# Will this change to a Trainium2 kernel pass its check?

The kernel runs 3 model parts in a row (tinystar, lstm, stablelm) on the 8 cores of one Trainium2 chip. It is written with Tile and Bass and kept as a source tree under src/, which a build step joins into one file. The check builds it, runs it in the instruction-level simulator with the race detector on, and compares the outputs with a reference. The source before the change passes.

## The change

~~~diff
--- a/src/tinystar/ffn.py
+++ b/src/tinystar/ffn.py
@@ -4,7 +4,7 @@
 from src.common.warm import warm
 from src.tinystar.config import B_M, B_UP, BLOCKS, D, EPS, G_M, KT, PARTS, UT
 from src.tinystar.project import normed
-GROUPS = ((0, 0, 4), (0, 4, 5), (0, 8, 0), (1, 0, 1), (1, 4, 4), (1, 8, 5))
+UP_BANKS = (4, 5, 0, 1, 4, 5)
 def chain(s, out, lhs, weights, part, ready, stop):
     n = 6 * len(weights)
     for k in range(n):
@@ -37,31 +37,25 @@
     norm.finish_stats(s, p, EPS)
     s.pe.wait(s.dve, s.dve.n)
     awake(3)
-def up(s, arena, p, l, weights):
-    nc, groups, counts = s.lanes.nc, [], {}
-    for g, (side, first, bank) in enumerate(GROUPS):
-        if g >= 4:
-            s.pe.wait(s.act, groups[g - 4])
-        ht = (p.ht, p.htx[l])[side]
-        for i in range(4):
-            t = first + i
-            w = weights[t // 6][:, :, t % 6::6]
+def up(s, arena, p, l, weights, side, counts):
+    nc, ht = s.lanes.nc, (p.ht, p.htx[l])[side]
+    for g, bank in enumerate(UP_BANKS[3 * side:3 * side + 3]):
+        if side and g:
+            s.pe.wait(s.act, counts[0, 4 * g - 1])
+        for t in range(4 * g, 4 * g + 4):
+            i, w = t % 4, weights[t // 6][:, :, t % 6::6]
             for k in range(KT):
                 last = nc.tensor.matmul(arena.bank(bank)[:, i * P:(i + 1) * P], lhsT=w[:, k, :], rhs=ht[:, k, :], start=k == 0, stop=k == KT - 1)
         n = s.pe.mark(last)
-        if side:
-            if first:
-                p.slots.free(s, weights[first // 4 - 1])
-            else:
-                arrived = n
+        first = n if g == 0 else first
+        if side and g:
+            p.slots.free(s, weights[g - 1])
         s.act.wait(s.pe, n)
-        for i in range(4):
-            t = first + i
-            n = s.act.mark(nc.scalar.activation(p.hid[:, side, t, :], arena.bank(bank)[:, i * P:(i + 1) * P], Act.Gelu_apprx_tanh,
-                                                bias=p.vec[l][:, B_UP + t:B_UP + t + 1]))
-            counts[side, t] = n
-        groups.append(n)
-    return counts, arrived
+        for t in range(4 * g, 4 * g + 4):
+            i = t % 4
+            counts[side, t] = s.act.mark(nc.scalar.activation(p.hid[:, side, t, :], arena.bank(bank)[:, i * P:(i + 1) * P], Act.Gelu_apprx_tanh,
+                                                              bias=p.vec[l][:, B_UP + t:B_UP + t + 1]))
+    return first
 def others(s, arena, p, weights, counts):
     for h, (cols, lane) in enumerate(zip(PARTS, (s.act, s.dve))):
         out = arena.bank(6 + h)[:, 0:cols.stop - cols.start]
@@ -92,9 +86,11 @@
     with Section(lanes, f"up{l}") as s:
         if beside:
             beside(s)
-        counts, arrived = up(s, arena, p, l, ups)
+        counts = {}
+        up(s, arena, p, l, ups, 0, counts)
+        own(s, arena, c, p, l, p.hid[:, 0], downs, D, 1, lambda k: s.pe.wait(s.act, counts[0, k]), False)
+        arrived = up(s, arena, p, l, ups, 1, counts)
         s.hand(s.act, p.hid)
-        own(s, arena, c, p, l, p.hid[:, 0], downs, D, 1, lambda k: s.pe.wait(s.act, counts[0, k]), False)
         others(s, arena, p, downs, counts)
         s.done(s.pe, p.ht, p.htx[l], *downs, p.hid, p.rows[l], c.ones, *pairs)
         s.done(s.act, p.vec[l], pairs[0], pairs[2], pairs[3])
--- a/src/tinystar/project.py
+++ b/src/tinystar/project.py
@@ -1,6 +1,7 @@
 from src.common import norm
 from src.common.order import Section
 from src.common.types import P, Act, Alu
+from src.common.warm import warm
 from src.tinystar.config import B_A, B_KV, B_Q, E, G_A, HEADS, KT, PARTS, PER, ROWS, SCALE
 def normed(s, arena, c, p, l, gain, bias):
     vec = p.vec[l]
@@ -45,7 +46,6 @@
             s.give(2 + n, lane)
             s.done(lane, arena.pairs[1 + n // 2])
         counts.append(ready)
-    p.slots.free(s, w)
     s.done(s.pe, p.ht, *arena.pairs[1:])
     s.done(s.dve, p.qt, p.vec[l])
     s.done(s.act, p.qt, p.vec[l])
@@ -57,7 +57,10 @@
         s.done(s.dve, p.mv, p.xn, *p.x)
         keys_values(s, arena, p, l, tiles)
         s.done(s.pe, p.xn, c.ident)
-        counts = queries(s, arena, p, l, p.slots.take(), tiles)
+        w = p.slots.take()
+        counts = queries(s, arena, p, l, w, tiles)
+        warm(s, arena, 0, c.ident[:], w[:, 0, 0:512], 7)
+        p.slots.free(s, w)
         c.table(s, Act.Exp)
         s.sp.wait(s.pe, counts[2])
         stream.pump(s, loads)
--- a/src/tinystar/start.py
+++ b/src/tinystar/start.py
@@ -1,6 +1,7 @@
 from src.common import moves, norm
 from src.common.order import Section
 from src.common.types import F32, P, Alu
+from src.common.warm import warm
 from src.tinystar import load
 from src.tinystar.config import E, EPS, NEG, PARTS, ROWS
 def gaps(nc, gap):
@@ -34,6 +35,9 @@
         stream.pump(s, 2)
         c.load_core(s)
         rows_beyond(s, p)
+        s.pe.wait(s.dve, s.dve.n - 2)
+        warm(s, arena, 0, c.ident[E:P, :], p.qt[E:P, 0, :], 8)
+        s.done(s.pe, p.qt)
         norm.stats(s, [p.tokens[:, part] for part in PARTS], p, EPS)
         for part, x in zip(PARTS, p.x):
             moves.copy(s, s.act, x[:], p.tokens[:, part])
~~~

## Review

The diff adds calls to warm in src/tinystar/project.py and src/tinystar/start.py and moves the free of the query weights after the call. This look at src/tinystar/project.py, the second file of the diff, asks which banks and waits surround queries and where w is last used.

~~~text
$ cat -n src/tinystar/project.py | sed -n '1,75p'
1	from src.common import norm
2	from src.common.order import Section
3	from src.common.types import P, Act, Alu
4	from src.tinystar.config import B_A, B_KV, B_Q, E, G_A, HEADS, KT, PARTS, PER, ROWS, SCALE
5	def normed(s, arena, c, p, l, gain, bias):
6	    vec = p.vec[l]
7	    ready = max(norm.centre(s, p.xn[:, part], x[:], p) for part, x in zip(PARTS, p.x))
8	    tiles = []
9	    for h, (lane, ks) in enumerate(((s.dve, range(4)), (s.act, range(4, KT)))):
10	        ps = arena.bank16(6 + h)
11	        n = norm.turn(s, c, 6 + h, ps, [p.xn[:, k::KT] for k in ks], ready)
12	        lane.wait(s.pe, n)
13	        for i, k in enumerate(ks):
14	            out = norm.scale(s, lane, p.ht[:, k, :], ps[:, i * P:(i + 1) * P], vec[:, gain + k:gain + k + 1], vec[:, bias + k:bias + k + 1])
15	            tiles.append((lane, out))
16	    return tiles
17	def chain(s, out, weights, p, tiles):
18	    for k in range(KT):
19	        s.pe.wait(*tiles[k])
20	        last = s.lanes.nc.tensor.matmul(out, lhsT=weights(k), rhs=p.ht[:, k, :], start=k == 0, stop=k == KT - 1)
21	    return s.pe.mark(last)
22	def keys_values(s, arena, p, l, tiles):
23	    out = arena.bank(0)[:, 0:P]
24	    n = chain(s, out, lambda k: p.wkv[l][:, k, :], p, tiles)
25	    s.dve.wait(s.pe, n)
26	    s.dve.mark(s.lanes.nc.vector.tensor_scalar(p.kv[:], out, p.vec[l][:, B_KV:B_KV + 1], None, Alu.add))
27	    s.hand(s.dve, p.kv)
28	    s.done(s.dve, arena.pairs[0])
29	    s.done(s.pe, p.wkv[l], arena.pairs[0])
30	def queries(s, arena, p, l, w, tiles):
31	    nc, counts = s.lanes.nc, []
32	    for n in range(HEADS // 2):
33	        out = arena.bank(2 + n)[:, 0:P]
34	        s.claim(s.pe, 2 + n)
35	        ready = chain(s, out, lambda k: w[:, k, n * P:(n + 1) * P], p, tiles)
36	        for half, lane in enumerate((s.act, s.dve)):
37	            h, rows = 2 * n + half, slice(half * E, (half + 1) * E)
38	            dst = p.qt[0:E, h // PER, :].rearrange("p (m h i) -> p m h i", h=PER, i=ROWS)[:, :, h % PER, :]
39	            src, bias = out[rows].rearrange("p (m i) -> p m i", i=ROWS), p.vec[l][rows, B_Q + h:B_Q + h + 1]
40	            lane.wait(s.pe, ready)
41	            if half:
42	                lane.mark(nc.vector.tensor_scalar(dst, src, SCALE, bias, Alu.mult, Alu.add))
43	            else:
44	                lane.mark(nc.scalar.activation(dst, src, Act.Identity, bias=bias, scale=SCALE))
45	            s.give(2 + n, lane)
46	            s.done(lane, arena.pairs[1 + n // 2])
47	        counts.append(ready)
48	    p.slots.free(s, w)
49	    s.done(s.pe, p.ht, *arena.pairs[1:])
50	    s.done(s.dve, p.qt, p.vec[l])
51	    s.done(s.act, p.qt, p.vec[l])
52	    return counts
53	def run(lanes, arena, c, p, l, stream, loads):
54	    norm.power(lanes, c, p)
55	    with Section(lanes, f"project{l}") as s:
56	        tiles = normed(s, arena, c, p, l, G_A, B_A)
57	        s.done(s.dve, p.mv, p.xn, *p.x)
58	        keys_values(s, arena, p, l, tiles)
59	        s.done(s.pe, p.xn, c.ident)
60	        counts = queries(s, arena, p, l, p.slots.take(), tiles)
61	        c.table(s, Act.Exp)
62	        s.sp.wait(s.pe, counts[2])
63	        stream.pump(s, loads)
64	        s.done(s.dve, p.ht, p.rstd)
65	        s.done(s.act, p.ht)
~~~

The lines show keys_values putting its result in bank 0 (line 23), read by s.dve at line 26, and queries freeing w at line 48 after chains in banks 2 + n. The diff now calls warm with argument 0 after queries, so bank 0 may be overwritten before line 26 has read it. From the import in the diff, this look at src/common/warm.py asks what warm writes and whether it waits or claims.

~~~text
$ cat -n src/common/warm.py | sed -n '1,30p'
1	def warm(s, arena, bank, lhs, rhs, n):
2	    s.claim(s.pe, bank)
3	    for _ in range(n):
4	        last = s.lanes.nc.tensor.matmul(arena.bank(bank), lhsT=lhs, rhs=rhs, start=True, stop=True)
5	    if n:
6	        s.pe.mark(last)
7	        s.done(s.pe, arena.pairs[bank // 2])
~~~

Warm claims the bank on s.pe (line 2), then writes the whole arena.bank(bank) and marks done on the pair. In keys_values line 28 calls s.done for the pair, with no s.give(0, ...) as queries has at line 45. From the import of Section in src/tinystar/project.py, this look at src/common/order.py asks what claim, give, done, hand and wait do.

~~~text
$ cat -n src/common/order.py | sed -n '1,80p'
1	class Lane:
2	    def __init__(self, engine, sem):
3	        self.engine, self.sem, self.n, self.seen = engine, sem, 0, {}
4	    def mark(self, inst, by=1):
5	        inst.then_inc(self.sem, by)
6	        self.n += by
7	        return self.n
8	    def wait(self, other, n):
9	        if n > self.seen.get(other, 0):
10	            self.engine.wait_ge(other.sem, n)
11	            self.seen[other] = n
12	    def wait_self(self):
13	        self.wait(self, self.n)
14	class Lanes:
15	    def __init__(self, tc, dmas):
16	        nc = tc.nc
17	        self.tc, self.nc = tc, nc
18	        self.spare = [tc.alloc_semaphore(f"dma{i}") for i in range(dmas)]
19	        self.pe = Lane(nc.tensor, tc.alloc_semaphore("lane_pe"))
20	        self.act = Lane(nc.scalar, tc.alloc_semaphore("lane_act"))
21	        self.dve = Lane(nc.vector, tc.alloc_semaphore("lane_dve"))
22	        self.pool = Lane(nc.gpsimd, tc.alloc_semaphore("lane_pool"))
23	        self.sp = Lane(nc.sync, None)
24	        self.dmas = []
25	    def dma(self):
26	        lane = Lane(None, self.spare.pop(0))
27	        self.dmas.append(lane)
28	        return lane
29	class Section:
30	    def __init__(self, lanes, name):
31	        self.lanes, self.name, self.keys, self.credits, self.arrivals = lanes, name, {}, {}, {}
32	        self.ends, self.hands, self.banks = {}, [], {}
33	        self.pe, self.act, self.dve, self.pool, self.sp = lanes.pe, lanes.act, lanes.dve, lanes.pool, lanes.sp
34	    def _all(self):
35	        return [self.pe, self.act, self.dve, self.pool, self.sp, *self.lanes.dmas]
36	    def __enter__(self):
37	        for lane in self._all():
38	            lane.n, lane.seen = 0, {}
39	        self.guard = self.lanes.tc.tile_critical(name=self.name, done=self.keys)
40	        self.guard.__enter__()
41	        return self
42	    def done(self, lane, *tensors):
43	        self.banks.update({(lane, t.name): (lane.n, t) for t in tensors if t.name.startswith("banks")})
44	        self.ends.setdefault(lane, {}).update((t.name, t) for t in tensors if not t.name.startswith("banks"))
45	    def hand(self, lane, *tensors, skip=0):
46	        self.hands.append((lane, lane.n + skip, tensors))
47	    def alone(self, c, lane, *tensors):
48	        self.hand(lane, *tensors)
49	        lane.mark(lane.engine.copy(c.spark[:], c.minus_half[:]) if lane is self.act else lane.engine.engine_nop())
50	    def early(self, lane, *tensors):
51	        lane.engine.clobber_nop([lane.engine.lower_ap(t[:]) for t in tensors])
52	    def give(self, what, lane, n=None):
53	        self.credits.setdefault(what, []).append((lane, lane.n if n is None else n))
54	    def claim(self, lane, *what):
55	        for one in what:
56	            for other, n in self.credits.pop(one, ()):
57	                lane.wait(other, n)
58	    def arrived(self, lane, tensor):
59	        for dma, n in self.arrivals.get(tensor.name, ()):
60	            lane.wait(dma, n)
61	    def load(self, lane, out, in_, *tensors, engine=None, run=None):
62	        cap = {"max_dma_last_dim": run} if run else {}
63	        n = lane.mark((engine or self.lanes.nc.sync).dma_start(out=out, in_=in_, **cap), 16)
64	        if tensors:
65	            self.done(lane, *tensors)
66	        return n
67	    def __exit__(self, *args):
68	        if args[0] is None:
69	            for (lane, _), (n, bank) in self.banks.items():
70	                self.keys.setdefault((lane.sem, n), []).append(bank[:])
71	            for lane, n, tensors in self.hands:
72	                self.keys.setdefault((lane.sem, min(n, lane.n)), []).extend(t[:] for t in tensors)
73	            for lane in self._all():
74	                if lane.n:
75	                    self.keys.setdefault((lane.sem, lane.n), []).extend(t[:] for t in self.ends.get(lane, {}).values())
76	        return self.guard.__exit__(*args)
~~~

Claim waits only on credits that give stored in the same Section (lines 52 to 57), so a claim of bank 0 without a credit waits for nothing: hazard one, bank 0 against src/tinystar/project.py line 26. Hazard two is the new s.pe.wait on s.dve.n - 2 and the reads of c.ident and p.qt rows E to P. From its hunk, this look at src/tinystar/start.py asks which s.dve marks write p.qt.

~~~text
$ cat -n src/tinystar/start.py | sed -n '1,60p'
1	from src.common import moves, norm
2	from src.common.order import Section
3	from src.common.types import F32, P, Alu
4	from src.tinystar import load
5	from src.tinystar.config import E, EPS, NEG, PARTS, ROWS
6	def gaps(nc, gap):
7	    for g in range(P // ROWS):
8	        nc.gpsimd.iota(gap[ROWS * g:ROWS * (g + 1), :], [[-128, 2], [-1, 8], [-8, 16]], base=0, channel_multiplier=8,
9	                       allow_small_or_imprecise_dtypes=True)
10	def rows_beyond(s, p):
11	    nc = s.lanes.nc
12	    s.dve.mark(nc.vector.memset(p.qt[E:P, :, :], 0.0))
13	    s.dve.mark(nc.vector.memset(p.kt[E:P, :, :], 1.0))
14	    s.dve.mark(nc.vector.memset(p.vt[:, :, E:], 1.0))
15	    s.done(s.dve, p.qt, p.kt, p.vt)
16	def masks(s, arena, c, p, gap):
17	    nc = s.lanes.nc
18	    s.dve.mark(nc.vector.tensor_scalar(gap[:], gap[:], c.core[:, 0:1], 0.0, Alu.add, Alu.is_ge))
19	    s.dve.wait_self()
20	    n = s.dve.mark(nc.vector.tensor_scalar(p.mask[:], gap[:], 1.0, -NEG, Alu.subtract, Alu.mult))
21	    s.pe.wait(s.dve, n)
22	    ps = arena.bank16(6)[:, 0:2 * P]
23	    n = moves.turn(s, c, ps, [p.mask[:, j * P:(j + 1) * P] for j in range(2)])
24	    moves.copy_after(s, s.act, p.maskt[:].rearrange("p j n -> p (j n)"), ps, (s.pe, n))
25	    s.done(s.dve, gap, p.mask, c.core)
26	    s.done(s.act, p.maskt, arena.pairs[3])
27	    s.done(s.pe, arena.pairs[3])
28	def run(lanes, arena, c, p, stream, ins, vectors):
29	    nc = lanes.nc
30	    gap = arena.region("act", skip=36 * 1024).take("gap", [P, 2 * P], F32)
31	    gaps(nc, gap)
32	    with Section(lanes, "start") as s:
33	        load.first_vectors(s, ins, p, 0, vectors, nc.scalar)
34	        stream.pump(s, 2)
35	        c.load_core(s)
36	        rows_beyond(s, p)
37	        norm.stats(s, [p.tokens[:, part] for part in PARTS], p, EPS)
38	        for part, x in zip(PARTS, p.x):
39	            moves.copy(s, s.act, x[:], p.tokens[:, part])
40	        s.done(s.act, p.tokens, *p.x)
41	        s.done(s.dve, p.tokens)
42	        load.first_columns(s, arena, c, p, 0, 4, vectors)
43	        s.done(s.pe, arena.pairs[2], c.ident)
44	        s.done(s.dve, arena.pairs[2])
45	    return gap
46	def later(lanes, arena, c, p, ins, gap, vectors):
47	    with Section(lanes, "masks") as s:
48	        masks(s, arena, c, p, gap)
49	        load.other_vectors(s, ins, p, 0, vectors)
50	        load.first_vectors(s, ins, p, 1, vectors)
51	        load.other_vectors(s, ins, p, 1, vectors)
52	        s.done(s.pe, p.mask, c.ident)
53	def second_vectors(lanes, arena, c, p):
54	    with Section(lanes, "vectors") as s:
55	        load.other_columns(s, p, 0)
56	        load.other_columns(s, p, 1)
57	        load.first_columns(s, arena, c, p, 1, 5, Arrived())
58	        s.done(s.pe, arena.pairs[2], c.ident)
59	        s.done(s.dve, arena.pairs[2])
60	class Arrived:
~~~

The same lines of src/common/order.py leave open whether a later s.pe.wait on s.dve inside the project Section, or a credit from norm, covers the read of bank 0. From the import in src/tinystar/project.py, this look at src/common/norm.py asks what turn and scale give, claim and return.

~~~text
$ cat -n src/common/norm.py | sed -n '1,70p'
1	from contextlib import nullcontext
2	from src.common import moves
3	from src.common.types import Act, Alu
4	def stats(s, chunks, p, eps):
5	    for i, x in enumerate(chunks):
6	        s.dve.mark(s.lanes.nc.vector.bn_stats(p.st[:, i, :], x))
7	    finish_stats(s, p, eps)
8	def finish_stats(s, p, eps):
9	    nc = s.lanes.nc
10	    s.dve.wait_self()
11	    s.dve.mark(nc.vector.bn_aggr(p.mv[:], p.st[:]))
12	    s.dve.wait_self()
13	    s.dve.mark(nc.vector.tensor_scalar(p.rstd[:], p.mv[:, 1:2], eps, None, Alu.add))
14	    s.hand(s.dve, p.rstd, p.st, p.mv)
15	def power(lanes, c, p, send=None):
16	    with lanes.tc.issue_after(send.ins) if send is not None else nullcontext():
17	        lanes.nc.gpsimd.tensor_tensor(p.rstd[:], p.rstd[:], c.minus_half[:], Alu.pow)
18	def centre(s, out, x, p):
19	    return s.dve.mark(s.lanes.nc.vector.tensor_scalar(out, x, p.mv[:, 0:1], p.rstd[:, 0:1], Alu.subtract, Alu.mult))
20	def turn(s, c, bank, ps, tiles, ready):
21	    s.claim(s.pe, bank)
22	    s.pe.wait(s.dve, ready)
23	    return moves.turn(s, c, ps, tiles)
24	def scale(s, lane, out, ps, gain, bias):
25	    nc = s.lanes.nc
26	    if lane is s.dve:
27	        return lane.mark(nc.vector.tensor_scalar(out, ps, gain, bias, Alu.mult, Alu.add))
28	    return lane.mark(nc.scalar.activation(out, ps, Act.Identity, bias=bias, scale=gain))
~~~

Line 12 of src/tinystar/start.py is the first of three memsets of rows_beyond, so s.dve.n - 2 right after them names that of p.qt; turn claims its own bank and waits on ready, earlier on s.dve than line 26. From claim and give in src/common/order.py and the names HEADS and E in the diff's files, this grep asks which lines of src give, claim or define the credits, p.qt, c.ident and the sizes.

~~~text
$ grep -rnE '\.give\(|\.claim\(|warm\(|awake|bank\(0\)|bank\(bank\)|HEADS.*=|PER, |^E[ ,]|ROWS.*= |"qt"|"ident"|def bank|"banks' src
src/duet.py:22:    def warm(self, n):
src/duet.py:24:            warm(s, self.arena, 5, self.c.ident[:], self.ls.w_back[:, 0, :], n)
src/duet.py:59:             self.turned_rows(0), self.turn(2), self.warm(4)),
src/duet.py:62:            (self.turn(2), self.pump(4), self.qkv(1), self.turn(1), self.rotate, self.turn(1), self.warm(4)),
src/duet.py:98:            warm(s, arena, 0, self.c.ident[:], sl.w[2][:, 0:2, :], 5)
src/tinystar/config.py:2:TOKENS, D, HEADS, E, FFN = 1024, 768, 12, 64, 3072
src/tinystar/config.py:12:ROWS = 32
src/tinystar/project.py:4:from src.tinystar.config import B_A, B_KV, B_Q, E, G_A, HEADS, KT, PARTS, PER, ROWS, SCALE
src/tinystar/project.py:23:    out = arena.bank(0)[:, 0:P]
src/tinystar/project.py:34:        s.claim(s.pe, 2 + n)
src/tinystar/project.py:38:            dst = p.qt[0:E, h // PER, :].rearrange("p (m h i) -> p m h i", h=PER, i=ROWS)[:, :, h % PER, :]
src/tinystar/project.py:45:            s.give(2 + n, lane)
src/tinystar/ffn.py:33:    awake = lambda n: warm(s, arena, 0, c.ident[:], rhs, n)
src/tinystar/ffn.py:34:    awake(6)
src/tinystar/ffn.py:36:    awake(4)
src/tinystar/ffn.py:39:    awake(3)
src/tinystar/ffn.py:50:                last = nc.tensor.matmul(arena.bank(bank)[:, i * P:(i + 1) * P], lhsT=w[:, k, :], rhs=ht[:, k, :], start=k == 0, stop=k == KT - 1)
src/tinystar/ffn.py:60:            n = s.act.mark(nc.scalar.activation(p.hid[:, side, t, :], arena.bank(bank)[:, i * P:(i + 1) * P], Act.Gelu_apprx_tanh,
src/tinystar/ffn.py:85:        warm(s, arena, 0, c.ident[:], ups[0][:, 0, 0:512], 4)
src/tinystar/ffn.py:107:        warm(s, arena, 0, c.ident[:], downs[1][:, 0, 0:512], 4)
src/tinystar/attend.py:5:from src.tinystar.config import E, GROUPS, JT, PER, ROWS, upper
src/tinystar/attend.py:37:        self.claim(bank, *([bank + 1] if m > 1 else []))
src/tinystar/attend.py:58:        self.claim(3)
src/tinystar/attend.py:70:        self.claim(bank)
src/tinystar/attend.py:72:        ps = self.arena.bank(bank)[:, 0:len(unit) * width].rearrange("p (j n) -> p j n", n=width)
src/tinystar/attend.py:84:        self.weighed[g, unit] = s.act.mark(self.nc.scalar.activation(p.pt[n % 4][:, 0:cols], self.arena.bank(bank)[:, 0:cols], Act.Exp))
src/tinystar/attend.py:91:            self.claim(bank)
src/tinystar/attend.py:95:                last = nc.tensor.matmul(self.arena.bank(bank)[:, m * P:m * P + E + 1], lhsT=p.pt[n % 4][:, at:at + P], rhs=p.vt[:, j, 0:E + 1],
src/tinystar/attend.py:111:        out, ident = ps.rearrange("p (h m i) -> p m h i", h=PER, i=ROWS), self.c.ident[:].rearrange("p (h i) -> p h i", i=ROWS)
src/tinystar/attend.py:112:        self.claim(3)
src/tinystar/attend.py:138:        warm(s, arena, 4, c.ident[:], p.qt[:, 0, :], 2)
src/tinystar/attend.py:166:        warm(s, arena, 0, c.ident[:], p.qt[:, 0, :], 3)
src/common/norm.py:21:    s.claim(s.pe, bank)
src/common/warm.py:1:def warm(s, arena, bank, lhs, rhs, n):
src/common/warm.py:2:    s.claim(s.pe, bank)
src/common/warm.py:4:        last = s.lanes.nc.tensor.matmul(arena.bank(bank), lhsT=lhs, rhs=rhs, start=True, stop=True)
src/common/arena.py:28:        self.pairs = [nc.alloc_psum_tensor(f"banks{2 * i}{2 * i + 1}", [P, 1024], F32) for i in range(4)]
src/common/arena.py:34:    def bank(self, i, n=1):
src/common/arena.py:37:    def bank16(self, i, n=1):
src/common/stream.py:14:            s.give(t.name, s.pe)
(97 lines in all)
~~~

The ffn hunks move own between the two halves of up, and hand p.hid after the second; this is hazard three: PSUM banks 0, 1, 4, 5 and own's banks, the slots.free order, and s.hand before others. From that hunk, this look at src/tinystar/ffn.py asks which banks own and others use and where each is read.

~~~text
$ cat -n src/tinystar/ffn.py | sed -n '1,80p'
1	from src.common import moves, norm
2	from src.common.order import Section
3	from src.common.types import P, Act, Alu
4	from src.common.warm import warm
5	from src.tinystar.config import B_M, B_UP, BLOCKS, D, EPS, G_M, KT, PARTS, UT
6	from src.tinystar.project import normed
7	GROUPS = ((0, 0, 4), (0, 4, 5), (0, 8, 0), (1, 0, 1), (1, 4, 4), (1, 8, 5))
8	def chain(s, out, lhs, weights, part, ready, stop):
9	    n = 6 * len(weights)
10	    for k in range(n):
11	        ready(k)
12	        s.arrived(s.pe, weights[k // 6])
13	        last = s.lanes.nc.tensor.matmul(out, lhsT=lhs[:, k, :], rhs=weights[k // 6][:, k % 6, part], start=k == 0, stop=stop and k == n - 1)
14	    return last
15	def own(s, arena, c, p, l, lhs, weights, row, h, ready=lambda k: None, stop=True):
16	    part = PARTS[h]
17	    out, bias = arena.bank(2 + h)[:, 0:part.stop - part.start], p.rows[l][:, row + part.start:row + part.stop]
18	    chain(s, out, lhs, weights, part, ready, False)
19	    return s.pe.mark(s.lanes.nc.tensor.matmul(out, lhsT=c.ones[:, 0:P], rhs=bias, start=False, stop=stop))
20	def residual(s, arena, p, ends, y=None):
21	    nc, counts = s.lanes.nc, []
22	    for h, (part, n) in enumerate(zip(PARTS, ends)):
23	        s.dve.wait(s.pe, n)
24	        out = arena.bank(2 + h)[:, 0:part.stop - part.start]
25	        counts.append(s.dve.mark(nc.vector.tensor_tensor(p.x[h][:] if y is None else y[:, part], p.x[h][:], out, Alu.add)))
26	        if y is None:
27	            s.dve.wait_self()
28	            s.dve.mark(nc.vector.bn_stats(p.st[:, h, :], p.x[h][:]))
29	    s.done(s.dve, arena.pairs[1])
30	    s.hand(s.dve, *p.x)
31	    return counts
32	def statistics(s, arena, c, p, rhs):
33	    awake = lambda n: warm(s, arena, 0, c.ident[:], rhs, n)
34	    awake(6)
35	    s.pe.wait(s.dve, s.dve.n)
36	    awake(4)
37	    norm.finish_stats(s, p, EPS)
38	    s.pe.wait(s.dve, s.dve.n)
39	    awake(3)
40	def up(s, arena, p, l, weights):
41	    nc, groups, counts = s.lanes.nc, [], {}
42	    for g, (side, first, bank) in enumerate(GROUPS):
43	        if g >= 4:
44	            s.pe.wait(s.act, groups[g - 4])
45	        ht = (p.ht, p.htx[l])[side]
46	        for i in range(4):
47	            t = first + i
48	            w = weights[t // 6][:, :, t % 6::6]
49	            for k in range(KT):
50	                last = nc.tensor.matmul(arena.bank(bank)[:, i * P:(i + 1) * P], lhsT=w[:, k, :], rhs=ht[:, k, :], start=k == 0, stop=k == KT - 1)
51	        n = s.pe.mark(last)
52	        if side:
53	            if first:
54	                p.slots.free(s, weights[first // 4 - 1])
55	            else:
56	                arrived = n
57	        s.act.wait(s.pe, n)
58	        for i in range(4):
59	            t = first + i
60	            n = s.act.mark(nc.scalar.activation(p.hid[:, side, t, :], arena.bank(bank)[:, i * P:(i + 1) * P], Act.Gelu_apprx_tanh,
61	                                                bias=p.vec[l][:, B_UP + t:B_UP + t + 1]))
62	            counts[side, t] = n
63	        groups.append(n)
64	    return counts, arrived
65	def others(s, arena, p, weights, counts):
66	    for h, (cols, lane) in enumerate(zip(PARTS, (s.act, s.dve))):
67	        out = arena.bank(6 + h)[:, 0:cols.stop - cols.start]
68	        n = s.pe.mark(chain(s, out, p.hid[:, 1], weights, cols, lambda k: s.pe.wait(s.act, counts[1, k]), True))
69	        moves.copy_after(s, lane, p.part[:, cols], out, (s.pe, n))
70	        s.hand(lane, p.part)
71	def run(lanes, arena, c, p, l, stream, exchange, loads, y=None, tail=None, beside=None):
72	    pairs = arena.pairs
73	    with Section(lanes, f"out{l}") as s:
74	        c.table(s, Act.Gelu_apprx_tanh)
75	        w_o = p.slots.take()
76	        residual(s, arena, p, [own(s, arena, c, p, l, p.mix, [w_o], 0, h) for h in range(2)])
77	        statistics(s, arena, c, p, w_o[:, 0, 0:512])
78	        p.slots.free(s, w_o)
79	        stream.pump(s, loads[0])
80	        s.done(s.pe, p.mix, p.rows[l], c.ones, pairs[1], c.ident)
~~~

The lines show side 0 in banks 4, 5, 0, own with h of 1 in bank 3, side 1 in banks 1, 4, 5 and others in banks 6 and 7; own calls s.arrived for its weights (line 12) and now stands ahead of the frees of ups. Hazard four follows: own may wait for a load that needs a slot freed later. This look at the rest of src/tinystar/ffn.py asks how downs is taken and pumped, and how arrived is used.

~~~text
$ cat -n src/tinystar/ffn.py | sed -n '80,130p'
80	        s.done(s.pe, p.mix, p.rows[l], c.ones, pairs[1], c.ident)
81	    norm.power(lanes, c, p)
82	    ups, downs = ([p.slots.take() for _ in range(BLOCKS)] for _ in range(2))
83	    with Section(lanes, f"norm{l}") as s:
84	        normed(s, arena, c, p, l, G_M, B_M)
85	        warm(s, arena, 0, c.ident[:], ups[0][:, 0, 0:512], 4)
86	        for lane in (s.dve, s.act):
87	            s.alone(c, lane, p.ht)
88	        s.done(s.dve, p.mv, p.rstd, p.xn, p.vec[l], *p.x, pairs[3])
89	        s.done(s.act, p.vec[l], pairs[3], c.spark, c.minus_half)
90	        s.done(s.pe, p.xn, c.ident, pairs[3], ups[0])
91	    exchange.to_peer(p.htx[l][:], p.ht[:])
92	    with Section(lanes, f"up{l}") as s:
93	        if beside:
94	            beside(s)
95	        counts, arrived = up(s, arena, p, l, ups)
96	        s.hand(s.act, p.hid)
97	        own(s, arena, c, p, l, p.hid[:, 0], downs, D, 1, lambda k: s.pe.wait(s.act, counts[0, k]), False)
98	        others(s, arena, p, downs, counts)
99	        s.done(s.pe, p.ht, p.htx[l], *downs, p.hid, p.rows[l], c.ones, *pairs)
100	        s.done(s.act, p.vec[l], pairs[0], pairs[2], pairs[3])
101	        s.done(s.dve, pairs[3])
102	        s.sp.wait(s.pe, arrived)
103	        stream.pump(s, loads[1])
104	    exchange.to_peer(p.partx[:], p.part[:])
105	    with Section(lanes, f"down{l}") as s:
106	        own(s, arena, c, p, l, p.hid[:, 0], downs, D, 0, stop=False)
107	        warm(s, arena, 0, c.ident[:], downs[1][:, 0, 0:512], 4)
108	        ends = [s.pe.mark(lanes.nc.tensor.matmul(arena.bank(2 + h)[:, 0:part.stop - part.start], lhsT=c.ident[:], rhs=p.partx[:, part], start=False,
109	                                                 stop=True)) for h, part in enumerate(PARTS)]
110	        sums = residual(s, arena, p, ends, y)
111	        if tail:
112	            tail(s, sums)
113	        else:
114	            statistics(s, arena, c, p, downs[1][:, 0, 0:512])
115	        p.slots.free(s, *downs)
116	        s.sp.wait(s.pe, ends[0])
117	        stream.pump(s, loads[2])
118	        s.done(s.pe, p.hid, p.partx, p.rows[l], pairs[1], c.ident, c.ones)
~~~

The grep pointed to src/common/stream.py line 14, where s.give stores t.name with s.pe. This look at src/common/stream.py asks what free, take and pump do, which decides hazard four and the effect of the later free of w in src/tinystar/project.py.

~~~text
$ cat -n src/common/stream.py | sed -n '1,60p'
1	RING = 10
2	class Load:
3	    def __init__(self, tensor, *copies, run=None):
4	        self.tensor, self.copies, self.names, self.run = tensor, copies, [tensor.name], run
5	    def over(self, *tensors):
6	        self.names += [t.name for t in tensors]
7	        return self
8	class Slots:
9	    def __init__(self, tensors):
10	        self.tensors, self.put, self.got = tensors, 0, 0
11	    def free(self, s, *tensors):
12	        s.hand(s.pe, *tensors)
13	        for t in tensors:
14	            s.give(t.name, s.pe)
15	    def load(self, view):
16	        self.put += 1
17	        t = self.tensors[(self.put - 1) % len(self.tensors)]
18	        return Load(t, (t[:], view), run=1536)
19	    def halves(self, low, high):
20	        load = self.load(low)
21	        half = load.tensor.shape[0] // 2
22	        return Load(load.tensor, (load.tensor[0:half], low), (load.tensor[half:], high), run=1536)
23	    def take(self):
24	        self.got += 1
25	        return self.tensors[(self.got - 1) % len(self.tensors)]
26	class Stream:
27	    def __init__(self, lanes):
28	        self.lanes = lanes
29	        self.rings = [lanes.dma() for i in range(RING)]
30	        self.loads, self.sent = [], 0
31	    def add(self, loads):
32	        self.loads += loads
33	    def pump(self, s, n=1):
34	        for load in self.loads[self.sent:self.sent + n]:
35	            lane = self.rings[self.sent % RING]
36	            s.sp.wait(lane, lane.n)
37	            s.claim(s.sp, *load.names)
38	            for out, in_ in load.copies:
39	                s.load(lane, out, in_, run=load.run)
40	            s.hand(lane, load.tensor)
41	            s.arrivals.setdefault(load.tensor.name, []).append((lane, lane.n))
42	            self.sent += 1
~~~

Hazard four closes: arrivals are filled by pump (line 41), which follows own and others in the up Section, and downs are taken before it. Left are hazard one, with no give for bank 0 in src/tinystar/project.py and s.claim of an empty credit, and the order of c.ident in start. This look in docs asks on what basis the race detector orders two accesses.

~~~text
$ grep -rnE '[Rr]ace|happens.before|vector clock' docs
(library or docs, not printed)
~~~

For hazard two, the new warm in src/tinystar/start.py follows c.load_core and reads c.ident before load.first_columns does its own work. From that call, this grep over src asks where ident is written, what load_core loads and what shape p.qt has.

~~~text
$ grep -rnE 'def load_core|self\.ident|\bqt\b.*=|"qt|PER\b.*= |self\.core\b|first_columns|load_core\(' src
src/tinystar/config.py:11:GROUPS, PER = 3, 4
src/tinystar/start.py:35:        c.load_core(s)
src/tinystar/start.py:42:        load.first_columns(s, arena, c, p, 0, 4, vectors)
src/tinystar/start.py:57:        load.first_columns(s, arena, c, p, 1, 5, Arrived())
src/tinystar/project.py:38:            dst = p.qt[0:E, h // PER, :].rearrange("p (m h i) -> p m h i", h=PER, i=ROWS)[:, :, h % PER, :]
src/tinystar/plan.py:17:        self.qt = act.take("ts_qt", [P, GROUPS, 512], BF16)
src/tinystar/attend.py:74:            nc.tensor.matmul(ps[:, i], lhsT=p.kt[:, j, :], rhs=p.qt[:, g, first * P:], start=i == 0, stop=False, skip_group_check=True)
src/tinystar/load.py:30:def first_columns(s, arena, c, p, l, bank, lane):
src/common/consts.py:8:        self.ident = region.take("ident", [P, P], BF16)
src/common/consts.py:10:        self.core = region.take("core_col", [P, 1], F32)
src/common/consts.py:12:        ident32 = self.ident32 = region.take("ident32", [P, P], F32)
src/common/consts.py:28:            s.dve.mark(nc.vector.tensor_copy(self.ident[:], ident32[:]))
src/common/consts.py:30:            s.done(s.dve, self.ident, self.ones, self.minus_half, ident32)
src/common/consts.py:31:    def load_core(self, s):
src/common/consts.py:32:        return s.load(self.loaded, self.core[:], self.count[:, bass.ds(self.pid, 1)], self.core, self.count)
src/lstm/config.py:4:FIRST_I, PER = 32, 12
src/stablelm/config.py:6:GROUPS, PER = 4, 32
src/stablelm/attend.py:30:                last = nc.tensor.matmul(ps[:, :, b % PER], lhsT=keys[:, b % CHUNK, :, t], rhs=p.qx[:, t, :, b], start=b % PER + t == 0,
src/stablelm/attend.py:31:                                        stop=b % PER + t == PER, skip_group_check=True)
src/stablelm/attend.py:97:                                        start=at == 0 and pair == 0, stop=b % PER == PER - 1 and pair == 1, skip_group_check=True)
~~~

The docs listing matched mostly the word trace and did not show the basis of the race detector. The other grep closes hazard two on sizes: src/tinystar/plan.py line 17 gives p.qt rows of 512 and src/common/consts.py line 28 makes c.ident by s.dve, ahead under its own done. From the docs listing, which names bass_interp.py, this grep in lib/concourse asks whether the detector orders by semaphores or by simulated time.

~~~text
$ grep -rnE 'race.detector|RaceDetector|race_detect|happens.before|vector.?clock' lib/concourse
(library or docs, not printed)
~~~

The matches name sender clocks in lib/concourse/race_detector.pyi and a vector clock in lib/concourse/tile_sem_assignment_rust.pyi, so ordering by semaphores rather than by elapsed time is likely, though the detector's code was not shown. Bank 0 in the project Section has a read by s.dve that no give records and no later wait of s.pe names. Does the check report that pair?

## Verdict

1. The change adds warm on bank 0 in src/tinystar/project.py and src/tinystar/start.py, and splits up in src/tinystar/ffn.py around own.
2. Project, before: keys_values writes bank 0 on s.pe (lines 23-24) and s.dve reads it at line 26. In that Section queries goes to banks 2 + n, so s.pe did not write bank 0 again. Line 28 records the pair with the s.dve count at that call, which __exit__ puts into the keys for Tile (src/common/order.py lines 43 and 69-70).
3. Project, now: warm writes the whole of bank 0 after queries. Its claim (src/common/warm.py line 2) waits only on credits from give (src/common/order.py lines 52-57). keys_values gives none for 0; line 45 gives 2 + n. The waits of s.pe on tiles (line 19) name s.dve and s.act marks from normed, issued before line 26. The overwrite is therefore unordered with the read. This weighs most. About six chains stand between, so values likely survive, but a detector by clocks likely reports it.
4. Start: s.dve.n - 2 is the memset of p.qt (line 12 of three marks); c.ident is written with its own done in src/common/consts.py. Closed.
5. Ffn: side 0 uses banks 4, 5, 0, own bank 3, side 1 banks 1, 4, 5 with waits on counts[0, 3] and counts[0, 7], others 6 and 7. Arrivals are filled by a later pump, so own waits on no freed slot. Closed.
6. The free of w follows warm, so its credit covers the read. Closed.

Forecast: data race.

## The check

~~~text
tile_stack_tinystar_lstm_stablelm.py: 35 modules, 1681 lines
E   concourse.bass_interp.WorkerRaceCondition: Worker process crashed during simulation: 1 (exit code 1), 2 (exit code 1), 3 (exit code 1), 4 (exit code 1), 5 (exit code 1), 6 (exit code 1), 7 (exit code 1), 8 (exit code 1)
E   Worker 1 raised bass_rust.PsumBankConflict: PSUM bank conflict (core 0): PE WRITE(banks01) and the earlier DVE READ(banks01) both use PSUM bank 0, partitions 0-31, and nothing orders them: the earlier instruction is DVE instruction #20 and engine PE is only synchronized with DVE instructions through #19. Two engines may not access one 2048-byte PSUM bank within the same 32-partition quadrant at the same time, reads included and whether or not their bytes overlap (here partitions 0-127 on DVE and 0-127 on PE): the bank is one single-ported RAM per partition and the hardware does not arbitrate. On trn2 the NEFF runs to completion and NRT reports TRAINIUM_NC_ERROR_TYPE_PSUM_COLLISION (NRT_EXEC_COMPLETED_WITH_ERR, code 1004), a colliding read can return corrupted data and a colliding Activation or DVE write is mostly dropped; measured for every pairing of a PE write, an Activation read or write and a DVE read or write in one block, clean across quadrants and across banks. Order the two with a semaphore wait, or put them on different banks. (neuron-cc's scheduler fences such pairs, in
E   Prior Instruction I-387 : DVE TensorScalarPtr wait:S[lane_pe]>=5 out=[dt.bfloat16@timed_kernel/ts_kv_104_set:[[128, 128], [1, 128]]] in=[dt.float32@banks01_set:[[1024, 128], [1, 128]], dt.float32@timed_kernel/ts_vec0_134_set+48:[[49, 128], [1, 1]]] op0=AluOpType.add reverse0=False op1=AluOpType.bypass reverse1=False apply_transpose=False is_tensor_scalar_addr=False is_scalar_tensor_tensor=False is_tensor_tensor_scan=False negate_second_output=False  update:S[lane_dve]++1 layer=timed_kernel
E   Current Instruction I-448 :  PE Matmult out=[dt.float32@banks01_set:[[1024, 128], [1, 512]]] in=[dt.bfloat16@timed_kernel/ts_w0_136_set:[[4608, 128], [1, 512]], dt.bfloat16@timed_kernel/ident_265_set:[[128, 128], [1, 128]]] start_tensor_calc=True stop_tensor_calc=True tile_size=(128, 128) tile_position=(0, 0)  layer=timed_kernel
E   Prior READ AP: PhysicalAccessPattern(ap=[[1024, 128], [1, 128]], offset=0, dtype=dt.float32, dynamic_ap_info=None, memref='banks01', memsetref='banks01_set', shape_register=None, bass_ap=None)
E   Current WRITE AP: PhysicalAccessPattern(ap=[[1024, 128], [1, 512]], offset=0, dtype=dt.float32, dynamic_ap_info=None, memref='banks01', memsetref='banks01_set', shape_register=None, bass_ap=None)
E   Prior Instruction Traceback:
E     File "test_sim_stack_tinystar_lstm_stablelm.py", line 1161, in test_tile_stack_tinystar_lstm_stablelm
E       _rtest()
E     File "test_sim_stack_tinystar_lstm_stablelm.py", line 867, in test_tile_stack_tinystar_lstm_stablelm
E       _ret = tile_stack_tinystar_lstm_stablelm_kernel(tc, ins, outs)
E     File "src/main.py:10, in tile_stack_tinystar_lstm_stablelm_kernel
E       schedule__run(tc, ins, outs)
E     File "src/schedule.py:50, in schedule__run
E       tinystar_layers__run(lanes, arena, c, ts, stream, exchange, ins, vectors, ls.y0, hand_over, lambda s: keys.turn(s, 14))
E     File "src/tinystar/layers.py:6, in tinystar_layers__run
E       tinystar_project__run(lanes, arena, c, p, l, stream, (1, 0)[l])
E     File "src/tinystar/project.py:58, in tinystar_project__run
E       tinystar_project__keys_values(s, arena, p, l, tiles)
E     File "src/tinystar/project.py:27, in tinystar_project__keys_values
E       s.dve.mark(s.lanes.nc.vector.tensor_scalar(p.kv[:], out, p.vec[l][:, tinystar_config__B_KV:tinystar_config__B_KV + 1], None, common_types__Alu.add))
E   Current Instruction Traceback:
E     File "test_sim_stack_tinystar_lstm_stablelm.py", line 1161, in test_tile_stack_tinystar_lstm_stablelm
E       _rtest()
E     File "test_sim_stack_tinystar_lstm_stablelm.py", line 867, in test_tile_stack_tinystar_lstm_stablelm
E       _ret = tile_stack_tinystar_lstm_stablelm_kernel(tc, ins, outs)
E     File "src/main.py:10, in tile_stack_tinystar_lstm_stablelm_kernel
E       schedule__run(tc, ins, outs)
E     File "src/schedule.py:50, in schedule__run
E       tinystar_layers__run(lanes, arena, c, ts, stream, exchange, ins, vectors, ls.y0, hand_over, lambda s: keys.turn(s, 14))
E     File "src/tinystar/layers.py:6, in tinystar_layers__run
E       tinystar_project__run(lanes, arena, c, p, l, stream, (1, 0)[l])
E     File "src/tinystar/project.py:62, in tinystar_project__run
E       common_warm__warm(s, arena, 0, c.ident[:], w[:, 0, 0:512], 7)
E     File "src/common/warm.py:4, in common_warm__warm
E       last = s.lanes.nc.tensor.matmul(arena.bank(bank), lhsT=lhs, rhs=rhs, start=True, stop=True)
E   (The other workers' errors are in this exception's `raised`, and on stderr.)
1 failed
~~~

## Finding the cause

The run answered yes: the check names s.pe's write of bank 0 from src/common/warm.py line 4 and the s.dve read from keys_values, with s.pe synchronized through DVE instruction 19 while the read is number 20. A credit for bank 0 after that read would give the claim of warm something to wait for. Does the check pass with it?

The message is a PSUM bank conflict on bank 0: the PE matmul from src/common/warm.py line 4, called at line 62 of the changed src/tinystar/project.py, against the DVE tensor_scalar of keys_values that reads banks01 into p.kv. PE was synchronized with DVE through instruction 19; the read is number 20. Warm does claim bank 0, but claim waits only on credits that give stored (src/common/order.py lines 52-57), and keys_values stores none. The waits of queries on tiles name marks of normed, issued before the read. The pair recorded by done goes into the keys for Tile under the s.dve count at that call (src/common/order.py lines 43 and 69-70); claim does not read it. The added warm call in run, on bank 0, set it off; before it, s.pe wrote bank 0 in this Section in keys_values alone. The patch gives bank 0 at the mark of the read.

~~~diff
--- a/src/tinystar/project.py
+++ b/src/tinystar/project.py
@@ -25,6 +25,7 @@
     n = chain(s, out, lambda k: p.wkv[l][:, k, :], p, tiles)
     s.dve.wait(s.pe, n)
     s.dve.mark(s.lanes.nc.vector.tensor_scalar(p.kv[:], out, p.vec[l][:, B_KV:B_KV + 1], None, Alu.add))
+    s.give(0, s.dve)
     s.hand(s.dve, p.kv)
     s.done(s.dve, arena.pairs[0])
     s.done(s.pe, p.wkv[l], arena.pairs[0])
~~~

The claim in warm now emits a wait of s.pe on the s.dve mark of the read, so the conflict on bank 0 should go. The read depends on the earlier key and value chain, so no cycle of waits is likely. The check likely passes, with the warm calls and the new order of up kept.

~~~text
tile_stack_tinystar_lstm_stablelm.py: 35 modules, 1682 lines
Relative error of output 0 in the simulator: 4.581e-03
Relative error of output 1 in the simulator: 4.905e-03
Relative error of output 2 in the simulator: 5.984e-03
1 passed
~~~

## Why

In src/tinystar/project.py, keys_values has PE write bank 0 and DVE read it into p.kv. The change adds a warm call after queries, and its matmuls write bank 0 again. The claim in src/common/warm.py waits on credits stored by give in the same Section, and keys_values stored none for bank 0; the waits of queries on tiles name marks of normed, issued before that read. The check raised a PsumBankConflict: PE was synchronized with DVE through instruction 19, and the read is number 20. With s.give(0, s.dve) after the read and the rest of the change kept, the check passed.

In these runs, PE writing bank 0 again after the DVE read failed without a credit from that read and held with one; the source before the change has no such later write in that Section.

Read before the verdict: src/tinystar/project.py:1-75, src/common/warm.py:1-30, src/common/order.py:1-80, src/tinystar/start.py:1-60, src/common/norm.py:1-70, src/tinystar/ffn.py:1-80, src/tinystar/ffn.py:80-130, src/common/stream.py:1-60.
